# Will this change to a Trainium2 kernel pass its check?

The kernel runs 3 model parts in a row (eva02, sana, gemma270) on the 8 cores of one Trainium2 chip. It is written with Tile and Bass and kept as a source tree under src/, which a build step joins into one file. The check builds it, runs it in the instruction-level simulator with the race detector on, and compares the outputs with a reference. The source before the change passes.

## The change

~~~diff
--- a/src/gemma270/ffn.py
+++ b/src/gemma270/ffn.py
@@ -47,8 +47,7 @@
     m.pe.wait(L.parts_at)
     m.bank_wait(3)
     for i in range(8):
-        part = L.parts[:, i, :].rearrange("p (k r b) -> p b r k", k=C.KT, b=2)
-        inst = m.nc.tensor.matmul(m.psum.bank(3, ROWS), m.const["eye"], part, start=i == 0, stop=i == 7)
+        inst = m.nc.tensor.matmul(m.psum.bank(3, ROWS), m.const["eye"], L.parts[:, i, :], start=i == 0, stop=i == 7)
     L.sum_at = m.pe.mark(inst)
 def residual_rows(m, L):
     m.dve.wait(L.all_at)
@@ -60,13 +59,14 @@
     m.bank_free(L.xrow_at, 4)
 def finish(m, L):
     v, dve = m.nc.vector, m.dve
-    total = m.psum.bank(3, ROWS).rearrange("p (n k) -> p n k", k=C.KT)
+    total = m.psum.bank(3, ROWS)
     m.act.wait(L.sum_at)
-    by_row = total.rearrange("p n k -> p k n").unsqueeze(3).to_broadcast([128, C.KT, N, C.KT])
-    squared = m.act.mark(m.nc.scalar.activation(L.wide.rearrange("p k (n j) -> p k n j", n=N), by_row, ACT.Square, bias=m.const["zero"][:, 0:1]))
+    by_row = total.rearrange("p (k r b) -> p k b r", k=C.KT, b=2).unsqueeze(4).to_broadcast([128, C.KT, 2, 8, C.KT])
+    squared = m.act.mark(m.nc.scalar.activation(L.wide.rearrange("p k (b r j) -> p k b r j", b=2, r=8), by_row, ACT.Square, bias=m.const["zero"][:, 0:1]))
     dve.wait(squared)
-    gain = L.one_plus[:, 15 : 15 + C.KT].unsqueeze(1).to_broadcast([128, N, C.KT])
-    gained = dve.mark(v.tensor_tensor(L.fin, total, gain, OP.mult))
+    gain = L.one_plus[:, 15 : 15 + C.KT].unsqueeze(1).unsqueeze(2).to_broadcast([128, 2, 8, C.KT])
+    by_seq = total.rearrange("p (k r b) -> p b r k", k=C.KT, b=2)
+    gained = dve.mark(v.tensor_tensor(L.fin.rearrange("p (b r) k -> p b r k", b=2), by_seq, gain, OP.mult))
     m.bank_free(gained, 3)
     ready = rms.by_row(m, L.rrow[0:ROWS, :], [L.wide[:, k, :] for k in range(C.KT)], C.D, 2, squared)
     m.pe.wait(gained)
--- a/src/sana/layer.py
+++ b/src/sana/layer.py
@@ -13,12 +13,11 @@
     beside_state()
 def from_state(m, L, cols, rows, beside_norm):
     project.begin(m, L, rows, 0, 1)
-    mix.shares(m, L, lambda: project.begin(m, L, rows, 2))
     ffn.clear_old(m, L)
-    project.project(m, L)
+    project.project(m, L, rows)
     back = beside_norm()
     project.turned(m, L, cols)
-    m.stream.hold("s_down1", m.exchange.sent["s_hT"])
+    m.stream.hold("s_down2", m.exchange.sent["s_hT"])
     m.preload("Gelu_apprx_tanh")
     back()
     ffn.up(m, L, cols)
--- a/src/sana/mix.py
+++ b/src/sana/mix.py
@@ -1,5 +1,5 @@
 from concourse import mybir
-from src.common import turn
+from src.common import turn, warm
 from src.sana import config as C
 OP = mybir.AluOpType
 def trade(m, L):
@@ -10,7 +10,8 @@
         inst = m.nc.vector.tensor_reduce(L.total, L.shares.rearrange("p r c -> p c r"), mybir.AxisListType.X, OP.add)
     L.state_at = m.exchange.spread("state", L.state, L.total, [m.dve.mark(inst)], repeat="R p c -> S p (R c)")
     m.stream.hold("s_up2", m.exchange.sent["state"])
-def shares(m, L, behind):
+PIECES = ((0, 2), (2, 4), (4, 6), (6, 9))
+def shares(m, L):
     v, t = m.nc.vector, m.nc.tensor
     m.pe.wait(L.state_at, L.qT_at)
     for j in range(4):
@@ -21,16 +22,17 @@
             inst = t.matmul(m.psum.bank(j)[:, at], L.qT[rows, g, :], L.state[rows, at], start=True, stop=True)
     sums = m.psum.banks(0, 4)[:, :, 0 : C.STATE].rearrange("p j (g e) -> p j g e", e=C.WITH_SUM)
     m.dve.wait(m.pe.mark(inst))
+    warm.keep(m, 5, 4)
     m.dve.wait(m.dve.mark(v.tensor_scalar(L.den, sums[:, :, :, C.HEAD], C.MIX_EPS, None, OP.add)))
     m.dve.wait(m.dve.mark(v.reciprocal(L.den, L.den)))
     out = L.mix.rearrange("p (g j e) -> p j g e", j=4, e=C.HEAD)
     L.mixT_at = []
-    for i, (a, b) in enumerate(((0, 2), (2, 4), (4, 6), (6, 9))):
+    for i, (a, b) in enumerate(PIECES):
         over, bank = L.den[:, :, a:b].unsqueeze(3).to_broadcast([128, 4, b - a, C.HEAD]), 4 + i % 2
         mark = m.dve.mark(v.tensor_tensor(out[:, :, a:b, :], sums[:, :, a:b, 0 : C.HEAD], over, OP.mult))
         turned = turn.blocks(m, bank, [L.mix[:, k * 128 : (k + 1) * 128] for k in range(a, b)], [mark])
         src = m.psum.half_words(bank, (b - a) * 128).rearrange("p (k t) -> p k t", t=128)
         L.mixT_at += [turn.out_plain(m, m.act, L.mixT[:, a:b, :], src, bank, turned)] * (b - a)
-    m.bank_free(mark, 0, 1, 2, 3)
-    behind()
+        m.bank_free(mark if b == C.KT else None, 0, 1, 2, 3)
+        yield
 
--- a/src/sana/project.py
+++ b/src/sana/project.py
@@ -1,7 +1,7 @@
 from concourse import mybir
 from src.common import dense, turn
 from src.common.norm import Moments
-from src.sana import config as C
+from src.sana import config as C, mix
 OP = mybir.AluOpType
 BANKS = (6, 7, 0)
 def begin(m, L, rows, *chunks):
@@ -10,13 +10,25 @@
         spans = [(lo, hi) for lo, hi in ((a, min(b, C.Y_WIDTH)), (C.Y_WIDTH, b)) if lo < hi]
         y = [(lo - a, m.const["eye"], L.y0[:, lo % C.Y_WIDTH : lo % C.Y_WIDTH + hi - lo]) for lo, hi in spans]
         dense.begin(m, BANKS[c], C.CHUNK, rows.row("sana_b_o", a, b), *y)
-def project(m, L):
+def tiles(m, L, c, ks):
+    w, last = m.stream.use(f"s_o{c}"), ks[-1] == C.KT - 1
+    done = dense.group(m, BANKS[c], C.CHUNK, lambda k: L.mixT[:, k, :], lambda k: w[:, k, :], ks, None, lambda k: L.mixT_at[k], first=False, last=last)
+    if last:
+        m.stream.done(f"s_o{c}", done)
+    return done
+def project(m, L, rows):
+    pieces = mix.shares(m, L)
+    next(pieces)
+    for a, b in mix.PIECES[:-1]:
+        next(pieces)
+        tiles(m, L, 0, range(a, b))
+    next(pieces, None)
     L.m2, L.x1_at = Moments(m, L.shelf, "s_m2", C.CHUNKS), []
     for c, bank in enumerate(BANKS):
-        w = m.stream.use(f"s_o{c}")
         a, b = c * C.CHUNK, (c + 1) * C.CHUNK
-        done = dense.group(m, bank, C.CHUNK, lambda k: L.mixT[:, k, :], lambda k: w[:, k, :], range(C.KT), None, lambda k: L.mixT_at[k], first=False)
-        m.stream.done(f"s_o{c}", done)
+        done = tiles(m, L, c, range(C.KT) if c else range(*mix.PIECES[-1]))
+        if c == 0:
+            begin(m, L, rows, 2)
         eps = m.const["eps_sana"] if c == C.CHUNKS - 1 else None
         L.x1_at.append((a, L.m2.leave(c, m.psum.bank(bank, C.CHUNK), L.x1[:, a:b], done, eps)))
         m.bank_free(L.x1_at[-1][1], bank)
~~~

## Review

The diff alters sana's mix.shares into a generator, reorders project.project, moves a stream hold from s_down1 to s_down2, and changes PSUM access patterns in gemma270's ffn.finish. Which files does src/ contain?

~~~text
$ wc -l src/*
     1 src/NAME
   206 src/build.py
    57 src/common/arena.py
   107 src/common/consts.py
    27 src/common/dense.py
    73 src/common/exchange.py
    77 src/common/machine.py
    33 src/common/norm.py
     3 src/common/order.py
    25 src/common/pair.py
    59 src/common/stream.py
    40 src/common/turn.py
     6 src/common/warm.py
   110 src/eva02/attend.py
    13 src/eva02/config.py
    62 src/eva02/ffn.py
    26 src/eva02/hidden.py
   108 src/eva02/layer.py
    96 src/eva02/norm_in.py
    47 src/eva02/peaks.py
    65 src/eva02/plan.py
    35 src/eva02/project.py
    40 src/eva02/qkv.py
    51 src/eva02/rope.py
    35 src/eva02/tokens.py
    77 src/gemma270/attend.py
    17 src/gemma270/cache.py
     8 src/gemma270/config.py
    78 src/gemma270/ffn.py
    27 src/gemma270/layer.py
    47 src/gemma270/plan.py
    28 src/gemma270/project.py
    76 src/gemma270/qkv.py
    22 src/gemma270/rms.py
    15 src/gemma270/tables.py
    12 src/main.py
    14 src/sana/config.py
    38 src/sana/ffn.py
    45 src/sana/layer.py
    35 src/sana/mix.py
    16 src/sana/norm_in.py
    46 src/sana/plan.py
    28 src/sana/project.py
    63 src/sana/qkv.py
   102 src/schedule.py
  2196 total
~~~

The listing shows 45 files, with src/sana/layer.py at 45 lines, src/sana/mix.py at 35 and src/sana/project.py at 28. What does src/sana/layer.py order around from_state?

~~~text
$ cat -n src/sana/layer.py | sed -n '1,45p'
1	from src.common import pair
2	from src.sana import config as C, ffn, mix, norm_in, project, qkv
3	def to_state(m, L, cols, rows, y0_at, beside_norm, beside_state):
4	    qkv.begin(m, rows, ("k", 2), ("v", 0))
5	    back = beside_norm()
6	    norm_in.turned(m, L, cols, y0_at)
7	    back()
8	    m.dve.mark(m.nc.vector.memset(L.part, 0.0))
9	    qkv.keys(m, L, rows)
10	    qkv.values(m, L, rows)
11	    mix.total(m, L, mix.trade(m, L))
12	    qkv.queries(m, L, cols)
13	    beside_state()
14	def from_state(m, L, cols, rows, beside_norm):
15	    project.begin(m, L, rows, 0, 1)
16	    mix.shares(m, L, lambda: project.begin(m, L, rows, 2))
17	    ffn.clear_old(m, L)
18	    project.project(m, L)
19	    back = beside_norm()
20	    project.turned(m, L, cols)
21	    m.stream.hold("s_down1", m.exchange.sent["s_hT"])
22	    m.preload("Gelu_apprx_tanh")
23	    back()
24	    ffn.up(m, L, cols)
25	    m.preload("Sqrt")
26	    L.sums = sums = pair.Sums(m, "s_part", L.part_peer, L.sent)
27	    rounded = []
28	    for c, (lane, (a, b)) in enumerate(zip((m.act, m.dve, m.act), C.SPANS)):
29	        rounded.append(sums.round(lane, 4 + c, a, b, ffn.down(m, L, rows, 1, c, 4)))
30	        if c == 1:
31	            sums.send(0, b, *rounded)
32	    sums.send(a, b, rounded[2])
33	    ffn.down(m, L, rows, 0, 0, 0)
34	def finish(m, L, rows):
35	    third = lambda *tiles: ffn.down(m, L, rows, 0, 2, 0, range(*tiles))
36	    add = lambda c: pair.finish(m, L.x1, L.y, c, *C.SPANS[c], L.sums.add(c, *C.SPANS[c]))
37	    ffn.down(m, L, rows, 0, 1, 0)
38	    third(0, 6)
39	    L.y_at += [add(0), add(1)]
40	    third(6, 9)
41	    yield
42	    third(9, 12)
43	    yield
44	    L.y_at.append(add(2))
45	    yield
~~~

The listing shows src/common/machine.py at 77 lines. How do mark, wait, bank_wait and bank_free keep their counts, and what does bank_free do with a None mark?

~~~text
$ cat -n src/common/machine.py | sed -n '1,77p'
1	from contextlib import contextmanager
2	from concourse import mybir
3	from src.common import arena
4	class Lane:
5	    def __init__(self, tc, engine, name):
6	        self.e = engine
7	        self.sem = tc.alloc_semaphore(f"{name}_count")
8	        self.n, self.seen, self.section = 0, {}, None
9	    def enter(self, section):
10	        self.n, self.section = 0, section
11	        self.seen = {k: v for k, v in self.seen.items() if k[1] is None}
12	    def mark(self, inst):
13	        inst.then_inc(self.sem, 1)
14	        self.n += 1
15	        return (self.sem, self.n, self.section)
16	    @property
17	    def so_far(self):
18	        return (self.sem, self.n, self.section)
19	    def wait(self, *marks):
20	        for m in marks:
21	            if isinstance(m, list):
22	                self.wait(*m)
23	            elif m is not None and m[2] in (None, self.section):
24	                sem, value, section = m
25	                key = (id(sem), section)
26	                if self.seen.get(key, 0) < value:
27	                    self.e.wait_ge(sem, value)
28	                    self.seen[key] = value
29	class Batch:
30	    def __init__(self, tc, name):
31	        self.sem = tc.alloc_semaphore(name)
32	        self.n = 0
33	    def add(self, lane, out, in_):
34	        lane.e.dma_start(out=out, in_=in_).then_inc(self.sem, 16)
35	        self.n += 16
36	    @property
37	    def all(self):
38	        return (self.sem, self.n, None)
39	class Machine:
40	    def __init__(self, tc, ins):
41	        nc = tc.nc
42	        self.tc, self.nc, self.ins = tc, nc, ins
43	        self.pe = Lane(tc, nc.tensor, "pe")
44	        self.act = Lane(tc, nc.scalar, "act")
45	        self.dve = Lane(tc, nc.vector, "dve")
46	        self.pool = Lane(tc, nc.gpsimd, "pool")
47	        self.sp = Lane(tc, nc.sync, "sp")
48	        self.lanes = (self.pe, self.act, self.dve, self.pool, self.sp)
49	        self.sbuf = arena.Sbuf(nc)
50	        self.psum = arena.Psum(nc)
51	        self.const = {}
52	        self.stream = None
53	        self.exchange = None
54	    @contextmanager
55	    def section(self, name):
56	        done = {}
57	        for lane in self.lanes:
58	            lane.enter(name)
59	        self.psum.free = [None] * 8
60	        before = {i.name for i in self.nc.all_instructions()}
61	        with self.tc.tile_critical(name=name, done=done):
62	            self.also, self.named = {}, []
63	            yield self
64	            body = [i for i in self.nc.all_instructions() if i.name not in before]
65	            mine = [*self.sbuf.touched(body), self.psum.t[:], *self.named]
66	            for lane in self.lanes[:4]:
67	                if lane.n:
68	                    done[(lane.sem, lane.n)] = mine
69	            for (sem, value, _), tensors in self.also.items():
70	                done[(sem, value)] = tensors
71	    def preload(self, function):
72	        self.nc.scalar.preload_act_table(getattr(mybir.ActivationFunctionType, function))
73	    def bank_wait(self, bank):
74	        self.pe.wait(self.psum.free[bank])
75	    def bank_free(self, mark, *banks):
76	        for b in banks:
77	            self.psum.free[b] = mark
~~~

In machine.py, Lane.mark counts per section (lines 12 to 15), bank_free overwrites one stored mark per bank (lines 75 to 77), and wait skips None (line 23). layer.py lines 20 to 33 order turned, hold, up and down. What does src/sana/mix.py do with banks 0 to 5?

~~~text
$ cat -n src/sana/mix.py | sed -n '1,35p'
1	from concourse import mybir
2	from src.common import turn
3	from src.sana import config as C
4	OP = mybir.AluOpType
5	def trade(m, L):
6	    return m.exchange.spread("shares", L.shares, L.part, [L.part_at], rearrange="R p (S c) -> S p R c")
7	def total(m, L, got):
8	    m.dve.wait(got)
9	    with m.nc.allow_low_precision("the sum is fp32, the result is a matmul operand"):
10	        inst = m.nc.vector.tensor_reduce(L.total, L.shares.rearrange("p r c -> p c r"), mybir.AxisListType.X, OP.add)
11	    L.state_at = m.exchange.spread("state", L.state, L.total, [m.dve.mark(inst)], repeat="R p c -> S p (R c)")
12	    m.stream.hold("s_up2", m.exchange.sent["state"])
13	def shares(m, L, behind):
14	    v, t = m.nc.vector, m.nc.tensor
15	    m.pe.wait(L.state_at, L.qT_at)
16	    for j in range(4):
17	        m.bank_wait(j)
18	    for g in range(C.GROUPS):
19	        for j in range(4):
20	            rows, at = slice(32 * j, 32 * j + 32), slice(g * C.WITH_SUM, (g + 1) * C.WITH_SUM)
21	            inst = t.matmul(m.psum.bank(j)[:, at], L.qT[rows, g, :], L.state[rows, at], start=True, stop=True)
22	    sums = m.psum.banks(0, 4)[:, :, 0 : C.STATE].rearrange("p j (g e) -> p j g e", e=C.WITH_SUM)
23	    m.dve.wait(m.pe.mark(inst))
24	    m.dve.wait(m.dve.mark(v.tensor_scalar(L.den, sums[:, :, :, C.HEAD], C.MIX_EPS, None, OP.add)))
25	    m.dve.wait(m.dve.mark(v.reciprocal(L.den, L.den)))
26	    out = L.mix.rearrange("p (g j e) -> p j g e", j=4, e=C.HEAD)
27	    L.mixT_at = []
28	    for i, (a, b) in enumerate(((0, 2), (2, 4), (4, 6), (6, 9))):
29	        over, bank = L.den[:, :, a:b].unsqueeze(3).to_broadcast([128, 4, b - a, C.HEAD]), 4 + i % 2
30	        mark = m.dve.mark(v.tensor_tensor(out[:, :, a:b, :], sums[:, :, a:b, 0 : C.HEAD], over, OP.mult))
31	        turned = turn.blocks(m, bank, [L.mix[:, k * 128 : (k + 1) * 128] for k in range(a, b)], [mark])
32	        src = m.psum.half_words(bank, (b - a) * 128).rearrange("p (k t) -> p k t", t=128)
33	        L.mixT_at += [turn.out_plain(m, m.act, L.mixT[:, a:b, :], src, bank, turned)] * (b - a)
34	    m.bank_free(mark, 0, 1, 2, 3)
35	    behind()
~~~

The change calls warm.keep(m, 5, 4) before the turns on bank 5. What does src/common/warm.py issue, on which memory, and with what wait?

~~~text
$ cat -n src/common/warm.py | sed -n '1,6p'
1	def keep(m, bank, count, *after):
2	    m.pe.wait(*after)
3	    m.bank_wait(bank)
4	    for _ in range(count):
5	        inst = m.nc.tensor.matmul(m.psum.bank(bank), m.const["hot"][:, 0, :], m.const["spare_row"], start=True, stop=True)
6	    m.bank_free(m.pe.mark(inst), bank)
~~~

keep (warm.py lines 2 to 6) waits for bank 5 and overwrites it, and bank_free in the last piece stores the DVE mark. Hazards: clear_old now earlier than shares, bank 5 overwritten earlier, s_o0 used earlier. What does src/sana/ffn.py clear, with which waits?

~~~text
$ cat -n src/sana/ffn.py | sed -n '1,38p'
1	from concourse import mybir
2	from src.common import dense
3	from src.sana import config as C
4	ACT = mybir.ActivationFunctionType
5	def clear_old(m, L):
6	    for g in range(2):
7	        m.dve.mark(m.nc.vector.memset(L.hidT[0 : C.OLD, g, C.HID_KT - 1, :], 0.0))
8	def up(m, L, cols):
9	    L.hidT_at = [[None] * C.HID_KT for _ in range(2)]
10	    for g, tokens in enumerate((L.hT, L.hT_peer)):
11	        for c, (a, b) in enumerate(C.UP):
12	            w = m.stream.use(f"s_up{c}")
13	            bank = (4 * g + c) % 4
14	            tiles = [slice(x, x + 128) for x in range(0, b - a - 127, 128)]
15	            if tiles[-1].stop < b - a:
16	                tiles.append(slice(b - a - 128, b - a))
17	            ready = lambda k: L.h2T_at[k] if g == 0 else L.peer_at
18	            done = dense.turned(m, bank, lambda k, t: w[:, k, t], lambda k: tokens[:, k, :], tiles, range(C.KT), ready)
19	            if g == 1:
20	                m.stream.done(f"s_up{c}", done)
21	            m.act.wait(done, cols.ready)
22	            for i in range(len(tiles)):
23	                k = a // 128 + i
24	                rows = slice(C.OLD if k == C.HID_KT - 1 else 0, 128)
25	                src = m.psum.bank(bank)[rows, i * 128 : (i + 1) * 128]
26	                bias = cols.col("sana_b_mup", k)[rows, :]
27	                L.hidT_at[g][k] = m.act.mark(m.nc.scalar.activation(L.hidT[rows, g, k, :], src, ACT.Gelu_apprx_tanh, bias=bias, scale=1.0))
28	            m.bank_free(L.hidT_at[g][k], bank)
29	def down(m, L, rows, g, c, base, tiles=range(C.HID_KT)):
30	    cols, own, last = slice(c * C.CHUNK, (c + 1) * C.CHUNK), g == 0, tiles[-1] == C.HID_KT - 1
31	    if own and tiles[0] == 0:
32	        dense.begin(m, base + c, C.CHUNK, rows.row("sana_b_mdown", c * C.CHUNK, (c + 1) * C.CHUNK))
33	    rhs = lambda k: m.stream.use_all(f"s_down{k // 3}", C.D)[:, k % 3, cols]
34	    mark = dense.group(m, base + c, C.CHUNK, lambda k: L.hidT[:, g, k, :], rhs, tiles, None, lambda k: L.hidT_at[g][k], first=not own, last=not own)
35	    if own and last and c == 2:
36	        for i in range(4):
37	            m.stream.done(f"s_down{i}", mark)
38	    return mark
~~~

What does src/sana/plan.py show of tile places and load order?

~~~text
$ cat -n src/sana/plan.py | sed -n '1,46p'
1	from src.common.arena import BF16, FP32, Shelf, region_start
2	from src.common.stream import Load, ktiles
3	from src.sana import config as C
4	Y0_AT = 27904
5	class Plan:
6	    def __init__(self, m, y0):
7	        self.y0, self.y_at = y0, []
8	        assert y0.tensor.manual_sbuf_range[0] == region_start("work") + Y0_AT
9	        w = Shelf(m.sbuf, "s", "work")
10	        self.z = w.put("z", [128, C.D], BF16)
11	        self.hT = w.put("hT", [128, C.KT, 128], BF16)
12	        self.x1 = w.put("x1", [128, C.D], FP32)
13	        self.mix = w.put("mix", [128, C.D], BF16)
14	        self.mixT = w.put("mixT", [128, C.KT, 128], BF16)
15	        self.part = w.put("part", [128, 8 * C.SHARE], FP32)
16	        self.total = w.put("total", [128, C.SHARE], BF16)
17	        self.den = w.put("den", [128, 4, C.GROUPS], FP32)
18	        self.shelf = w
19	        mark = w.at + 1024
20	        w2 = Shelf(m.sbuf, "s", "work", mark)
21	        self.k = w2.put("k", [128, C.D], BF16)
22	        self.v = w2.put("v", [128, C.HEADS, C.WITH_SUM], BF16)
23	        self.qT = w2.put("qT", [128, C.KT, 128], BF16)
24	        assert w2.at <= Y0_AT, w2.at
25	        w3 = Shelf(m.sbuf, "s", "work", mark)
26	        self.hidT = w3.put("hidT", [128, 2, C.HID_KT, 128], BF16)
27	        self.y = w3.put("y", [128, C.D], BF16)
28	        self.sent = w3.put("sent", [128, C.D], BF16)
29	        assert w3.at <= Y0_AT, w3.at
30	        self.hT_peer = m.exchange.box("s_hT_peer", [128, C.KT, 128], BF16)
31	        self.part_peer = m.exchange.box("s_part_peer", [128, C.D], BF16)
32	        self.shares = m.exchange.box("s_shares", [128, 8, C.SHARE], FP32)
33	        self.state = m.exchange.box("s_state", [128, 8 * C.SHARE], BF16)
34	def loads(ins):
35	    w = {k: ins["sana_w_" + k] for k in ("q", "k", "v", "o", "mup", "mdown")}
36	    out = []
37	    for n in "kvqo":
38	        for c in range(C.CHUNKS):
39	            out.append(Load(f"s_{n}{c}", [(0, [128, C.KT, C.CHUNK], ktiles(w[n], c * C.CHUNK, (c + 1) * C.CHUNK))]))
40	    for c, (a, b) in enumerate(C.UP):
41	        out.append(Load(f"s_up{c}", [(0, [128, C.KT, b - a], ktiles(w["mup"], a, b))]))
42	    for i in range(3):
43	        out.append(Load(f"s_down{i}", [(0, [128, 3, C.D], ktiles(w["mdown"][i * 384 : (i + 1) * 384, :], 0, C.D))]))
44	    tail = [(0, [128, 2, C.D], ktiles(w["mdown"][1152:1408, :], 0, C.D)), (2 * C.D, [128, 1, C.D], ktiles(w["mdown"][C.HID - 128 :, :], 0, C.D))]
45	    out.append(Load("s_down3", tail))
46	    return out
~~~

How does src/schedule.py arrange sana's from_state and stream issue calls?

~~~text
$ cat -n src/schedule.py | sed -n '1,80p'
1	from concourse import mybir
2	from src.common import consts, order
3	from src.common.arena import Shelf
4	from src.common.exchange import Exchange
5	from src.common.machine import Machine
6	from src.common.stream import Stream
7	from src.eva02 import attend, layer as eva02, project, tokens
8	from src.eva02.plan import Plan as EvaPlan, loads as eva_loads
9	from src.gemma270 import cache, layer as gemma, tables as gemma_tables
10	from src.gemma270.plan import Plan as GemmaPlan, cols as gemma_cols, load_cache, loads as gemma_loads
11	from src.sana import layer as sana, norm_in, qkv as sana_qkv
12	from src.sana.plan import Plan as SanaPlan, loads as sana_loads
13	EVA_COLS = [("eva02_g_m", 8), ("eva02_b_m", 8), ("eva02_g_hid", 11), ("eva02_b_hid", 11), ("eva02_b_q", 1), ("eva02_b_k", 1), ("eva02_b_v", 1)]
14	SANA_COLS = [("sana_g_a", 9), ("sana_b_a", 9), ("sana_g_m", 9), ("sana_b_m", 9), ("sana_b_q", 9), ("sana_b_mup", 12)]
15	ROWS = [("eva02_b_gate", 0, 0), ("sana_b_o", 0, 1344), ("eva02_b_up", 32, 0), ("sana_b_mdown", 32, 1344)]
16	ROWS += [("sana_b_k", 64, 0), ("sana_b_v", 64, 1152), ("eva02_b_o", 96, 0), ("eva02_b_down", 96, 1024)]
17	def store(nc, pid, out, sent, own, a=0, b=128):
18	    if a == 0:
19	        nc.sync.dma_start(out=order.blocks(out[:, :])[0], in_=own)
20	    target = out[:, :].rearrange("(p s) d -> p s d", s=8)
21	    source = sent.rearrange("(s p) d -> p s d", s=8)
22	    nc.sync.dma_start(out=target[a:b, 1:8], in_=source[a:b, 1:8], cond=pid == 0)
23	def program(tc, ins, outs):
24	    nc = tc.nc
25	    y0_all = nc.dram_tensor("y0_all", [1024, 1024], outs[0].dtype)[:, :]
26	    y1_all = nc.dram_tensor("y1_all", [1024, 1152], outs[0].dtype)[:, :]
27	    m = Machine(tc, ins)
28	    m.stream, m.exchange = Stream(m), Exchange(m)
29	    m.stream.plan(eva_loads(ins) + sana_loads(ins) + gemma_loads(ins))
30	    E = EvaPlan(m)
31	    S = SanaPlan(m, E.y)
32	    G = GemmaPlan(m, S.y)
33	    shelf = Shelf(m.sbuf, "c", "const")
34	    consts.place(m, shelf)
35	    cols = consts.Columns(m, shelf, "e", EVA_COLS)
36	    scols = consts.Columns(m, shelf, "s", SANA_COLS)
37	    gcols = consts.Columns(m, shelf, "g", gemma_cols())
38	    rows = consts.Rows(m, shelf, 2496)
39	    strided = consts.Strided(m, shelf, "eva02_g_a", "eva02_b_a")
40	    def turn_keys(groups, banks, *lanes):
41	        back = [cache.turn_keys(m, G, n, bank) for n, bank in zip(groups, banks)]
42	        return lambda: [write(lane) for write, lane in zip(back, lanes)]
43	    with m.section("eva02_sana"):
44	        consts.load(m, m.act)
45	        tokens.load_all(m, E, lambda: strided.load(m.sp))
46	        consts.build(m)
47	        for x in (cols, scols, gcols):
48	            x.clear()
49	        cols.load(m.sp)
50	        eva02.begin(m, E)
51	        eva02.fill(m, E)
52	        rows.clear()
53	        eva02.projections(m, E, cols, strided)
54	        hello = m.exchange.hello(E.arm_at["k", 1])
55	        attend.run(m, E)
56	        m.preload("Sqrt")
57	        small = [lambda: rows.load(m.sp, ROWS), lambda: scols.load(m.sp), lambda: gcols.load(m.sp), lambda: tokens.load_own(m, E)]
58	        for load, upto in zip(small, ("e_gate0", "e_up0", "e_gate1", "e_up1")):
59	            m.stream.issue(upto=upto)
60	            load()
61	        m.stream.issue(upto="e_up2")
62	        load_cache(m, G, "k", E.early_free)
63	        load_cache(m, G, "v", [], [0])
64	        m.sp.wait(hello)
65	        project.trade(m, E, rows, lambda: turn_keys((0, 1), (3, 6), m.dve, m.act)())
66	        scols.turn(4)
67	        gcols.turn(5)
68	        m.sp.wait(m.exchange.sent["mix"])
69	        m.stream.issue(upto="e_down3")
70	        take = lambda i, view, out, mark: norm_in.take(m, S, i, view, out, mark)
71	        at_end = lambda: sana_qkv.begin(m, rows, ("k", 0), ("k", 1))
72	        eva02.rest(m, E, cols, rows, take, lambda: turn_keys([2], [7], m.act), at_end)
73	        load_cache(m, G, "v", [E.own_free], [1])
74	        def beside_norm():
75	            there.append(m.exchange.to_first("y0", y0_all, E.y, [at for _, at in E.y_at]))
76	            return turn_keys((3, 8), (7, 6), m.act, m.act)
77	        there = []
78	        sana.to_state(m, S, scols, rows, E.y_at, beside_norm, lambda: gemma_tables.build(m, G, gcols))
79	        sana.from_state(m, S, scols, rows, lambda: turn_keys((4, 5, 6, 7), (7, 1, 2, 3), m.dve, m.dve, m.dve, m.dve))
80	        m.stream.issue()
~~~

Bank 5 must be free before warm.keep writes it. Which banks does src/sana/qkv.py use in queries before shares, and which readers do they have?

~~~text
$ cat -n src/sana/qkv.py | sed -n '1,63p'
1	from concourse import mybir
2	from src.common import dense
3	from src.sana import config as C
4	ACT = mybir.ActivationFunctionType
5	OP = mybir.AluOpType
6	BANKS = {"k": 0, "v": 3}
7	OPEN = [("k", 0), ("k", 1), ("k", 2), ("v", 0)]
8	def term(rows, n, c):
9	    return rows.row(f"sana_b_{n}", c * C.CHUNK, (c + 1) * C.CHUNK)
10	def begin(m, rows, *which):
11	    for n, c in which:
12	        dense.begin(m, BANKS[n] + c, C.CHUNK, term(rows, n, c))
13	def chunk(m, L, rows, n, c):
14	    w = m.stream.use(f"s_{n}{c}")
15	    bias = None if (n, c) in OPEN else term(rows, n, c)
16	    done = dense.group(m, BANKS[n] + c, C.CHUNK, lambda k: L.hT[:, k, :], lambda k: w[:, k, :], range(C.KT), bias, lambda k: L.hT_at[k], first=bias is not None)
17	    m.stream.done(f"s_{n}{c}", done)
18	    return done
19	def keys(m, L, rows):
20	    for c in range(C.CHUNKS):
21	        m.act.wait(chunk(m, L, rows, "k", c))
22	        mark = m.act.mark(m.nc.scalar.activation(L.k[:, c * C.CHUNK : (c + 1) * C.CHUNK], m.psum.bank(c, C.CHUNK), ACT.Relu, bias=m.const["zero"][:, 0:1]))
23	        m.bank_free(mark, c)
24	    L.k_at = mark
25	HEADS = C.HEADS // C.CHUNKS
26	STATE_BANKS = (6, 6, 7)
27	def values(m, L, rows):
28	    m.dve.mark(m.nc.vector.memset(L.v[:, :, C.HEAD : C.WITH_SUM], 1.0))
29	    L.v_at = []
30	    for c in range(C.CHUNKS):
31	        m.dve.wait(chunk(m, L, rows, "v", c))
32	        src = m.psum.bank(3 + c, C.CHUNK).rearrange("p (h e) -> p h e", e=C.HEAD)
33	        L.v_at.append(m.dve.mark(m.nc.vector.tensor_copy(L.v[:, c * HEADS : (c + 1) * HEADS, 0 : C.HEAD], src)))
34	        m.bank_free(L.v_at[c], 3 + c)
35	        if c:
36	            state(m, L, c - 1)
37	    state(m, L, c)
38	def state(m, L, c):
39	    bank = STATE_BANKS[c]
40	    m.pe.wait(L.k_at, L.v_at[c])
41	    if bank not in STATE_BANKS[:c]:
42	        m.bank_wait(bank)
43	    for h in range(c * HEADS, (c + 1) * HEADS):
44	        g, j = divmod(h, 4)
45	        out = m.psum.bank(bank)[32 * j : 32 * j + 32, g * C.WITH_SUM : (g + 1) * C.WITH_SUM]
46	        inst = m.nc.tensor.matmul(out, L.k[:, h * 32 : h * 32 + 32], L.v[:, h, :], start=True, stop=True)
47	    if bank not in STATE_BANKS[c + 1 :]:
48	        a, b = STATE_BANKS.index(bank) * HEADS // 4 * C.WITH_SUM, (c + 1) * HEADS // 4 * C.WITH_SUM
49	        m.dve.wait(m.pe.mark(inst))
50	        L.part_at = m.dve.mark(m.nc.vector.tensor_copy(L.part[:, a:b], m.psum.bank(bank)[:, a:b]))
51	        m.bank_free(L.part_at, bank)
52	def queries(m, L, cols):
53	    L.qT_at = []
54	    for c in range(C.CHUNKS):
55	        w = m.stream.use(f"s_q{c}")
56	        done = dense.turned(m, c, lambda k, t: w[:, k, t * 128 : (t + 1) * 128], lambda k: L.hT[:, k, :], range(3), range(C.KT))
57	        m.stream.done(f"s_q{c}", done)
58	        m.act.wait(done, cols.ready)
59	        for t in range(3):
60	            src = m.psum.bank(c)[:, t * 128 : (t + 1) * 128]
61	            mark = m.act.mark(m.nc.scalar.activation(L.qT[:, c * 3 + t, :], src, ACT.Relu, bias=cols.col("sana_b_q", c * 3 + t), scale=1.0))
62	        m.bank_free(mark, c)
63	        L.qT_at.append(mark)
~~~

Before shares, bank 5's last reader in sana is the v copy on DVE that frees it (qkv.py lines 33 and 34), with banks 0 to 2 for queries. Tile shapes are given in plan.py, and the arena places the tiles. How does src/common/arena.py place tiles?

~~~text
$ cat -n src/common/arena.py | sed -n '1,57p'
1	from concourse import mybir
2	FP32, BF16 = mybir.dt.float32, mybir.dt.bfloat16
3	WIDTH = {FP32: 4, BF16: 2}
4	BASE, END = 16512, 228320
5	SLOT_BYTES, SLOTS = 7168, 15
6	REGIONS = {
7	    "const": 10624,
8	    "ring": SLOT_BYTES * SLOTS,
9	    "early": 34816,
10	    "mail": 15680,
11	}
12	REGIONS["work"] = END - BASE - sum(REGIONS.values())
13	def region_start(name):
14	    at = BASE
15	    for key, size in REGIONS.items():
16	        if key == name:
17	            return at
18	        at += size
19	    raise KeyError(name)
20	class Sbuf:
21	    def __init__(self, nc):
22	        self.nc = nc
23	        self.placed = {}
24	        nc.alloc_sbuf_tensor("slab", [128, END - BASE], mybir.dt.uint8)
25	        assert nc.sbuf_base == END, nc.sbuf_base
26	    def place(self, name, shape, dtype, region, offset):
27	        n = WIDTH[dtype]
28	        for d in shape[1:]:
29	            n *= d
30	        assert offset % 32 == 0 and offset + n <= REGIONS[region], f"{name}: {offset}+{n} > {REGIONS[region]}"
31	        at = region_start(region) + offset
32	        self.placed[name] = self.nc.alloc_sbuf_tensor_at(name, list(shape), dtype, offset=at)[:]
33	        return self.placed[name]
34	    def touched(self, instructions):
35	        aps = [getattr(a, "bass_ap", None) for i in instructions for a in (*i.ins, *i.outs)]
36	        names = {a.tensor.name for a in aps if a is not None}
37	        return [t for t in self.placed.values() if t.tensor.name in names]
38	class Shelf:
39	    def __init__(self, sbuf, prefix, region, offset=0):
40	        self.sbuf, self.prefix, self.region, self.at = sbuf, prefix, region, offset
41	    def put(self, name, shape, dtype):
42	        n = WIDTH[dtype]
43	        for d in shape[1:]:
44	            n *= d
45	        t = self.sbuf.place(f"{self.prefix}_{name}", shape, dtype, self.region, self.at)
46	        self.at += -(-n // 32) * 32
47	        return t
48	class Psum:
49	    def __init__(self, nc):
50	        self.t = nc.alloc_psum_tensor("banks", [128, 8, 512], FP32)
51	        self.free = [None] * 8
52	    def bank(self, b, cols=512):
53	        return self.t[:, b, 0:cols]
54	    def banks(self, b, n):
55	        return self.t[:, b : b + n, :]
56	    def half_words(self, b, cols=1024):
57	        return self.t[:, b, :].bitcast(BF16)[:, 0:cols]
~~~

plan.py lines 19 to 26 place hidT over k, v and qT from one mark, clear_old writes hidT on DVE with no wait of its own (ffn.py lines 5 to 7), and shares later reads qT on PE. Which values do sana's KT, HEADS, WITH_SUM, OLD and HID_KT have for the offsets?

~~~text
$ grep -rnE = src/sana/config.py
1:D, HID, HEADS, HEAD = 1152, 2880 // 2, 36, 32
2:EPS, MIX_EPS = 1e-5, 1e-6
3:KT = D // 128
4:CHUNK = 384
5:CHUNKS = D // CHUNK
6:SPANS = tuple((c * CHUNK, (c + 1) * CHUNK) for c in range(CHUNKS))
7:UP = [(a, min(a + CHUNK, HID)) for a in range(0, HID, CHUNK)]
8:HID_KT = -(-HID // 128)
9:OLD = 128 * HID_KT - HID
10:WITH_SUM = HEAD + 1
11:GROUPS = HEADS // 4
12:STATE = GROUPS * WITH_SUM
13:SHARE = -(-STATE // 8)
14:Y_WIDTH = 1024
~~~

DVE may be ordered with qT's writers and readers by waits that stand before clear_old. Between mix.total and clear_old stands gemma_tables.build. Which marks does DVE wait for in src/gemma270/tables.py?

~~~text
$ cat -n src/gemma270/tables.py | sed -n '1,15p'
1	from concourse import mybir
2	OP = mybir.AluOpType
3	def build(m, L, cols):
4	    v, dve = m.nc.vector, m.dve
5	    dve.wait(cols.ready, m.exchange.sent["mix"])
6	    c = cols.t
7	    dve.mark(v.tensor_scalar(L.one_plus, c[:, 0:20], 1.0, None, OP.add))
8	    dve.mark(v.tensor_copy(L.gain[:, 0:4, :], c[:, 20:22].unsqueeze(1).to_broadcast([128, 4, 2])))
9	    dve.wait(dve.mark(v.tensor_copy(L.gain[:, 4, :], c[:, 22:24])))
10	    cos, sin = c[:, 24:25], c[:, 25:26]
11	    dve.mark(v.tensor_scalar(L.rot[:, 0, :, :], L.gain, cos, None, OP.mult))
12	    dve.mark(v.tensor_scalar(L.rot[:, 1, :, 0:1], L.gain[:, :, 1:2], sin, -1.0, OP.mult, OP.mult))
13	    L.tables_at = dve.mark(v.tensor_scalar(L.rot[:, 1, :, 1:2], L.gain[:, :, 0:1], sin, None, OP.mult))
14	def one_plus(L, i, n):
15	    return L.one_plus[:, 5 * i : 5 * i + 5].unsqueeze(2).to_broadcast([128, 5, n])
~~~

config.py gives HID 1440, KT 9, HID_KT 12, OLD 96, HEADS 36, WITH_SUM 33; tables.py line 5 makes DVE wait for cols.ready and sent mix, not for qT. The reads leave the qT overlap unordered.

## Verdict

1. The diff moves mix.shares into project.project, after ffn.clear_old (layer.py 16 to 18), interleaves s_o0 tiles with turns, and adds warm.keep on bank 5.
2. Memory: plan.py 19 to 26 places k, v, qT and hidT from one mark. k takes 2304 bytes and v 2376, padded to 2400, so qT spans 4704 to 7008. hidT[0:96, 1, 11] starts at 23 x 256 = 5888 and ends at 6144, inside qT groups 4 and 5.
3. Before: shares made DVE wait for the last qT matmul (mix.py 23), so the memset came after qT's readers.
4. Now: ffn.py 7 has no wait. DVE's earlier waits (mix.py 8, tables.py 5) name no qT mark, and PE waits for state_at and qT_at (mix.py 15), not for the memset. The memset is unordered with ACT's write (qkv.py 61) and PE's read (mix.py 21). The g=0 memset, 2816 to 3072, hits v, whose PE readers DVE awaited (qkv.py 49).
5. Bank 5: freed by v's copy (qkv.py 34), awaited by keep. s_o0 precedes s_up2's hold. Both are closed.
6. The qT race weighs most and likely fires.

Forecast: data race.

## The check

~~~text
tile_stack_eva02_sana_gemma270.py: 43 modules, 2047 lines
E   concourse.bass_interp.WorkerRaceCondition: Worker process crashed during simulation: 5 (exit code 1), 6 (exit code 1), 7 (exit code 1), 8 (exit code 1)
E   Worker 5 raised bass_rust.RaceCondition: Single-core race (core 4)
E   WRITE(timed_kernel/s_hidT_148) without proper synchronization with prior op WRITE(timed_kernel/s_qT_147) which is Activation instruction #108, but this WRITE is only synchronized with Activation instructions through #103.
E   Prior Instruction I-3780 : ACT Activation out=[dt.bfloat16@timed_kernel/s_qT_147_set+512:[[1152, 128], [1, 128]]] in=[dt.float32@banks_set+640:[[4096, 128], [1, 128]], dt.float32@timed_kernel/c_cols_s_211_set+40:[[57, 128], [1, 1]], 1, 0] func=ActivationFunctionType.Relu  update:S[act_count]++1 layer=timed_kernel
E   Current Instruction I-3829 : DVE Memset out=[dt.uint32@timed_kernel/s_hidT_148_set+1472:[[1536, 96], [1, 64]]] mode=Const constant=0  update:S[dve_count]++1 layer=timed_kernel
E   Prior WRITE AP: PhysicalAccessPattern(ap=[[1152, 128], [1, 128]], offset=512, dtype=dt.bfloat16, dynamic_ap_info=None, memref='timed_kernel/s_qT_147', memsetref='timed_kernel/s_qT_147_set', shape_register=None, bass_ap=None)
E   Current WRITE AP: PhysicalAccessPattern(ap=[[1536, 96], [1, 64]], offset=1472, dtype=dt.uint32, dynamic_ap_info=None, memref='timed_kernel/s_hidT_148', memsetref='timed_kernel/s_hidT_148_set', shape_register=None, bass_ap=None)
E   Shadow view of prior WRITE:1551
E   Shadow view of current WRITE:1609
E   Prior Instruction Traceback:
E     File "test_sim_stack_eva02_sana_gemma270.py", line 1161, in test_tile_stack_eva02_sana_gemma270
E       _rtest()
E     File "test_sim_stack_eva02_sana_gemma270.py", line 867, in test_tile_stack_eva02_sana_gemma270
E       _ret = tile_stack_eva02_sana_gemma270_kernel(tc, ins, outs)
E     File "src/main.py:12, in tile_stack_eva02_sana_gemma270_kernel
E       schedule__program(tc, ins, outs)
E     File "src/schedule.py:78, in schedule__program
E       sana_layer__to_state(m, S, scols, rows, E.y_at, beside_norm, lambda: gemma270_tables__build(m, G, gcols))
E     File "src/sana/layer.py:12, in sana_layer__to_state
E       sana_qkv__queries(m, L, cols)
E     File "src/sana/qkv.py:61, in sana_qkv__queries
E       mark = m.act.mark(m.nc.scalar.activation(L.qT[:, c * 3 + t, :], src, sana_qkv__ACT.Relu, bias=cols.col("sana_b_q", c * 3 + t), scale=1.0))
E   Current Instruction Traceback:
E     File "test_sim_stack_eva02_sana_gemma270.py", line 1161, in test_tile_stack_eva02_sana_gemma270
E       _rtest()
E     File "test_sim_stack_eva02_sana_gemma270.py", line 867, in test_tile_stack_eva02_sana_gemma270
E       _ret = tile_stack_eva02_sana_gemma270_kernel(tc, ins, outs)
E     File "src/main.py:12, in tile_stack_eva02_sana_gemma270_kernel
E       schedule__program(tc, ins, outs)
E     File "src/schedule.py:79, in schedule__program
E       sana_layer__from_state(m, S, scols, rows, lambda: turn_keys((4, 5, 6, 7), (7, 1, 2, 3), m.dve, m.dve, m.dve, m.dve))
E     File "src/sana/layer.py:16, in sana_layer__from_state
E       sana_ffn__clear_old(m, L)
E     File "src/sana/ffn.py:7, in sana_ffn__clear_old
E       m.dve.mark(m.nc.vector.memset(L.hidT[0 : sana_config__OLD, g, sana_config__HID_KT - 1, :], 0.0))
E   caused by RuntimeError: in instruction I-3829: OpDebugInfo(OpDebugInfoData { op_name: None, tensorizer_id: None, filename: Some("tile_stack_eva02_sana_gemma270.py"), lineno: Some(1695), bass_funcname: Some("sana_ffn__clear_old"), kernel_name: Some("test_tile_stack_eva02_sana_gemma270:timed_kernel"), 
E   (The other workers' errors are in this exception's `raised`, and on stderr.)
1 failed
~~~

## Finding the cause

The DVE memset of s_hidT, I-3829 from ffn.py line 7, races with ACT's write of s_qT, I-3780 from qkv.py line 61. Which lines now stand around clear_old in src/sana/layer.py?

~~~text
$ cat -n src/sana/layer.py | sed -n '1,33p'
1	from src.common import pair
2	from src.sana import config as C, ffn, mix, norm_in, project, qkv
3	def to_state(m, L, cols, rows, y0_at, beside_norm, beside_state):
4	    qkv.begin(m, rows, ("k", 2), ("v", 0))
5	    back = beside_norm()
6	    norm_in.turned(m, L, cols, y0_at)
7	    back()
8	    m.dve.mark(m.nc.vector.memset(L.part, 0.0))
9	    qkv.keys(m, L, rows)
10	    qkv.values(m, L, rows)
11	    mix.total(m, L, mix.trade(m, L))
12	    qkv.queries(m, L, cols)
13	    beside_state()
14	def from_state(m, L, cols, rows, beside_norm):
15	    project.begin(m, L, rows, 0, 1)
16	    ffn.clear_old(m, L)
17	    project.project(m, L, rows)
18	    back = beside_norm()
19	    project.turned(m, L, cols)
20	    m.stream.hold("s_down2", m.exchange.sent["s_hT"])
21	    m.preload("Gelu_apprx_tanh")
22	    back()
23	    ffn.up(m, L, cols)
24	    m.preload("Sqrt")
25	    L.sums = sums = pair.Sums(m, "s_part", L.part_peer, L.sent)
26	    rounded = []
27	    for c, (lane, (a, b)) in enumerate(zip((m.act, m.dve, m.act), C.SPANS)):
28	        rounded.append(sums.round(lane, 4 + c, a, b, ffn.down(m, L, rows, 1, c, 4)))
29	        if c == 1:
30	            sums.send(0, b, *rounded)
31	    sums.send(a, b, rounded[2])
32	    ffn.down(m, L, rows, 0, 0, 0)
33	def finish(m, L, rows):
~~~

A memset after the shares must still precede PE's reads of hidT in ffn.down. On which engines does src/common/norm.py issue leave and rows?

~~~text
$ cat -n src/common/norm.py | sed -n '1,33p'
1	from concourse import mybir
2	from src.common.arena import FP32
3	OP = mybir.AluOpType
4	ACT = mybir.ActivationFunctionType
5	def over_root(m, out, x, eps, after, scale=1.0):
6	    m.act.wait(after, m.const["ones_at"])
7	    root = m.act.mark(m.nc.scalar.activation(out, x, ACT.Sqrt, bias=eps, scale=scale))
8	    m.dve.wait(root)
9	    return m.dve.mark(m.nc.vector.reciprocal(out, out))
10	class Moments:
11	    def __init__(self, m, shelf, name, pieces):
12	        self.m = m
13	        self.stats = shelf.put(f"{name}_stats", [128, pieces, 6], FP32)
14	        self.mv = shelf.put(f"{name}_mv", [128, 2], FP32)
15	        self.rstd = shelf.put(f"{name}_rstd", [128, 1], FP32)
16	    def piece(self, i, view, *after):
17	        self.m.dve.wait(*after)
18	        self.last = self.m.dve.mark(self.m.nc.vector.bn_stats(self.stats[:, i, :], view))
19	        return self.last
20	    def close(self, eps):
21	        m, v = self.m, self.m.nc.vector
22	        m.dve.wait(self.last)
23	        self.joined = m.dve.mark(v.bn_aggr(self.mv, self.stats.rearrange("p a b -> p (a b)")))
24	        self.ready = over_root(m, self.rstd, self.mv[:, 1:2], eps, self.joined)
25	    def leave(self, i, view, out, after, eps=None):
26	        seen = self.piece(i, view, after)
27	        if eps is not None:
28	            self.close(eps)
29	        self.m.act.wait(seen)
30	        return self.m.act.mark(self.m.nc.scalar.copy(out, view))
31	    def rows(self, out, in_, *after):
32	        self.m.dve.wait(self.ready, *after)
33	        return self.m.dve.mark(self.m.nc.vector.tensor_scalar(out, in_, self.mv[:, 0:1], self.rstd, OP.subtract, OP.mult))
~~~

layer.py lines 16 and 17 show clear_old standing directly before project, and norm.py lines 17 to 18 and 32 to 33 show that piece and rows wait and run on DVE, so a memset placed between them keeps a DVE mark after it. Does the check pass with the two lines exchanged?

The message names the DVE memset I-3829 of s_hidT (ffn.py line 7) and the ACT write I-3780 of s_qT (qkv.py line 61). plan.py lines 19 to 26 put the two on shelves that begin at one mark, and hidT[0:96, 1, 11], bytes 5888 to 6144, lies in qT, bytes 4704 to 7008. DVE was ordered with Activation only through instruction 103, and the write is 108. Before the change, mix.shares ran whole before clear_old, and its DVE wait for the last matmul (mix.py, m.dve.wait(m.pe.mark(inst))), which itself waits for qT_at, ordered the memset after qT's writer and reader. The change moved shares into project.project, so layer.py line 16 now clears hidT ahead of that wait, with no order against the writes and reads of qT.

~~~diff
--- a/src/sana/layer.py
+++ b/src/sana/layer.py
@@ -13,8 +13,8 @@
     beside_state()
 def from_state(m, L, cols, rows, beside_norm):
     project.begin(m, L, rows, 0, 1)
+    project.project(m, L, rows)
     ffn.clear_old(m, L)
-    project.project(m, L, rows)
     back = beside_norm()
     project.turned(m, L, cols)
     m.stream.hold("s_down2", m.exchange.sent["s_hT"])
~~~

The check likely passes. The memset then follows DVE's wait for the qT matmuls, which covers the ACT writes, and still precedes the DVE instructions of project.turned whose marks in h2T_at PE waits for in ffn.up before ffn.down reads hidT.

~~~text
tile_stack_eva02_sana_gemma270.py: 43 modules, 2047 lines
Relative error of output 0 in the simulator: 4.547e-03
Relative error of output 1 in the simulator: 4.136e-03
Relative error of output 2 in the simulator: 5.522e-03
1 passed
~~~

The fix was run again with one part left out at a time (lines of the changed kernel):
- src/sana/layer.py:16: needed; without it: E   AttributeError: 'sana_plan__Plan' object has no attribute 'm2'. Did you mean: 'm1'?
- src/sana/layer.py:17: needed; without it: E   concourse.bass_interp.WorkerRaceCondition: Worker process crashed during simulation: 1 (exit code 1), 2 (exit code 1), 3 (exit code 1), 4 (exit code 1), 5 (exit code 1), 6 (exit code 1), 7 (exit c

## Why

In src/sana/plan.py the shelves of qT and hidT begin at one mark, and hidT[0:96, 1, 11] falls inside qT. The memset in src/sana/ffn.py line 7 has no wait of its own. Before the change mix.shares ran first, and its DVE wait for the last matmul, which PE issues after waiting for qT_at, stood ahead of the memset. The change calls shares from project.project, after clear_old. The check reported a RaceCondition between the memset of s_hidT and Activation instruction 108, a write of s_qT, with the memset synchronized only through 103. With the two lines exchanged in src/sana/layer.py, the check passed.

In these runs the memset of hidT failed when issued ahead of shares' DVE wait and held when issued after it.

Read before the verdict: src/sana/layer.py:1-45, src/common/machine.py:1-77, src/sana/mix.py:1-35, src/common/warm.py:1-6, src/sana/ffn.py:1-38, src/sana/plan.py:1-46, src/schedule.py:1-80, src/sana/qkv.py:1-63, src/common/arena.py:1-57, src/gemma270/tables.py:1-15.
